# Will this change to a Trainium2 kernel pass its check?

The kernel runs 3 model parts in a row (starcoder3, gmlpb, pe) on the 8 cores of one Trainium2 chip. It is written with Tile and Bass and kept as a source tree under src/, which a build step joins into one file. The check builds it, runs it in the instruction-level simulator with the race detector on, and compares the outputs with a reference. The source before the change passes.

## The change

~~~diff
--- a/src/pe/mlp.py
+++ b/src/pe/mlp.py
@@ -8,9 +8,11 @@
         pe.wait(s.m["e", "w_up"], *(s.m["eh2", t] for t in range(TILES)))
         for k in range(8):
             last = pe.e.matmul(ps[:, :T], lhsT=s.ew["w_up"][:, k, m * 128 : (m + 1) * 128], rhs=s.eh2[:, k], start=k == 0, stop=k == 7)
+            if (m, k) == (1, 3):
+                s.m["spread"] = next(spread)
         blocks.append((b, ps[:, :T], pe.mark(last)))
-        if m < 2:
-            s.m["spread"] = next(spread)
+        if m == 0:
+            next(spread)
     rstd, shift = s.espread[:, 0], s.espread[:, 1]
     dve.wait(*s.m["spread"], s.m["egw"])
     for m, (b, ps, done) in enumerate(blocks):
~~~

## Review

The diff moves one step of the generator spread in src/pe/mlp.py: the second of up's two now falls inside block 1 after k equal to 3, while the first still follows block 0, now as a bare next. What does the whole function around the hunk look like, and where are spread, ps, b and pe.mark set?

~~~text
$ cat -n src/pe/mlp.py | sed -n '1,60p'
1	from src.common.fold import window
2	from src.common.kit import ALU, ACT
3	from src.pe.config import PIECES, T, TILES
4	def up(s, ring, spread):
5	    pe, act, dve, blocks = s.pe, s.act, s.dve, []
6	    for m in range(4):
7	        b, ps = ring.take(pe)
8	        pe.wait(s.m["e", "w_up"], *(s.m["eh2", t] for t in range(TILES)))
9	        for k in range(8):
10	            last = pe.e.matmul(ps[:, :T], lhsT=s.ew["w_up"][:, k, m * 128 : (m + 1) * 128], rhs=s.eh2[:, k], start=k == 0, stop=k == 7)
11	        blocks.append((b, ps[:, :T], pe.mark(last)))
12	        if m < 2:
13	            s.m["spread"] = next(spread)
14	    rstd, shift = s.espread[:, 0], s.espread[:, 1]
15	    dve.wait(*s.m["spread"], s.m["egw"])
16	    for m, (b, ps, done) in enumerate(blocks):
17	        i, tmp = s.etmp.take(dve)
18	        dve.wait(done)
19	        for c in [slice(128 * t, 128 * t + 128) for t in range(TILES)] if m == 3 else [slice(0, T)]:
20	            x = dve.mark(dve.e.tensor_tensor(tmp[:, 0, c], ps[:, c], rstd[:, c], ALU.mult))
21	            dve.wait(x)
22	            last = dve.mark(dve.e.scalar_tensor_tensor(tmp[:, 1, c], shift[:, c], s.egw[:, m, 0:1], tmp[:, 0, c], ALU.mult, ALU.add))
23	            act.wait(last)
24	            mark = act.mark(act.e.activation(s.ehid[:, m, c], tmp[:, 1, c], ACT.Gelu_apprx_tanh, bias=s.egw[:, m, 1:2], scale=1.0))
25	            s.m["ehid", c.start // 128] = mark
26	        ring.give(b, x)
27	        s.etmp.give(i, mark)
28	def scale(s):
29	    dve = s.dve
30	    dve.wait(s.m["e", "w_down"], s.m["els_m"], s.m["eb_down"])
31	    for k in range(4):
32	        s.m["e", "w_down"] = dve.mark(dve.e.tensor_tensor(s.ew["w_down"][:, k], s.ew["w_down"][:, k], s.elm, ALU.mult))
33	    s.m["ebd"] = dve.mark(dve.e.tensor_tensor(s.ebd, s.ebd, s.elm[:48], ALU.mult))
34	def residual(s):
35	    x = s.ex2s.rearrange("p R f -> p (R f)")
36	    s.dve.wait(s.m["ex2s"], s.m["ebd"])
37	    s.m["ex2b"] = s.dve.mark(s.dve.e.tensor_tensor(x, x, s.ebd, ALU.add))
38	def down(s, ring):
39	    pe, marks = s.pe, []
40	    for j, c in enumerate(PIECES):
41	        for t in range(TILES):
42	            b, ps = ring.take(pe)
43	            ps = ps[:, : c.stop - c.start]
44	            pe.wait(s.m["e", "w_down"], s.m["ehid", t])
45	            for k in range(4):
46	                last = pe.e.matmul(ps, lhsT=s.ehid[:, k, t * 128 : (t + 1) * 128], rhs=s.ew["w_down"][:, k, c], start=k == 0, stop=k == 3)
47	            done = pe.mark(last)
48	            clock = s.dve if t % 2 else s.act
49	            clock.wait(done, *s.m["block1_over"])
50	            out = s.epart[:, t, c]
51	            mark = clock.mark(clock.e.copy(out, ps) if clock is s.act else clock.e.tensor_copy(out, ps))
52	            ring.give(b, mark)
53	            marks.append(mark)
54	        s.m["egot", j] = s.exchange.scatter(f"edn{j}", s.egot[:, :, c], s.epart[:, :, c], "R (S p) i f -> S (R p) i f", marks)
55	def seed(s, ring):
56	    s.m["y2"] = []
57	    for c in PIECES:
58	        b, ps = ring.take(s.pe)
59	        s.pe.wait(s.m["ex2b"], s.m["comb"])
60	        s.pe.e.matmul(ps[:48, : c.stop - c.start], lhsT=s.c["ident"][:48, :48], rhs=s.ex2s.rearrange("p R f -> p (R f)")[:, c], start=True, stop=False)
~~~

The lines show block 0 still ending with pe.mark at line 11 before a next, and line 15 waiting on s.m spread; they do not show where spread and ring come from. Where do the generator, espread and s.m spread occur in src/?

~~~text
$ grep -rnE spread src
src/pe/mlp.py:4:def up(s, ring, spread):
src/pe/mlp.py:13:            s.m["spread"] = next(spread)
src/pe/mlp.py:14:    rstd, shift = s.espread[:, 0], s.espread[:, 1]
src/pe/mlp.py:15:    dve.wait(*s.m["spread"], s.m["egw"])
src/pe/order.py:76:    spread = out.statistics(s, [B(5), B(6)])
src/pe/order.py:80:    mlp.up(s, B(1, 2, 3, 4), spread)
src/pe/plan.py:20:    s.espread = under(f.at_ - f.first, "espread", [128, 2, T])
src/pe/out.py:57:    steps = norm.spread(s, vals, s.ehilo, s.erows, s.espread, rings)
src/common/norm.py:37:def spread(s, vals, hilo, rows, out, rings):
~~~

The generator is norm.spread in src/common/norm.py line 37, made in out.statistics at src/pe/out.py line 57 and handed over at src/pe/order.py lines 76 and 80. What does each step of norm.spread emit, on which engine, and what does it yield?

~~~text
$ cat -n src/common/norm.py | sed -n '1,60p'
1	from src.common.kit import I32, ALU, AX, EPS
2	SEED, C0, C1 = float(0x5F1FFFF9), 1.68191391, 0.703952253
3	def root(s, v, y, ready):
4	    s.dve.wait(ready)
5	    s.pool.wait(s.dve.mark(s.dve.e.tensor_scalar(v, v, EPS, None, ALU.add)), s.m["half"])
6	    half = s.half[v.base_partition() : v.base_partition() + v.shape[0], : v.shape[1]]
7	    return s.pool.mark(s.pool.e.tensor_tensor(y, v, half, ALU.pow))
8	def rsqrt1(s, v, y, t, w):
9	    d = s.dve
10	    chain = lambda ins: d.wait(d.mark(ins))
11	    d.e.tensor_scalar(w[:, 0:1], v, -C1, -C1 * EPS, ALU.mult, ALU.add)
12	    d.e.tensor_scalar(w[:, 1:2], v, -0.5, -0.5 * EPS, ALU.mult, ALU.add)
13	    chain(d.e.tensor_scalar(v, v, EPS, None, ALU.add))
14	    chain(d.e.tensor_scalar(t.bitcast(I32), v.bitcast(I32), 1, None, ALU.logical_shift_right))
15	    chain(d.e.tensor_scalar(y.bitcast(I32), t.bitcast(I32), -1.0, SEED, ALU.mult, ALU.add))
16	    for i, c0 in enumerate((C0, 1.5)):
17	        chain(d.e.tensor_scalar(t, y, w[:, i : i + 1], y, ALU.mult, ALU.mult))
18	        chain(d.e.scalar_tensor_tensor(y, t, c0, y, ALU.add, ALU.mult))
19	def finish1(s, got, c, width, arrived):
20	    d = s.dve
21	    d.wait(arrived)
22	    chain = lambda ins: d.wait(d.mark(ins))
23	    chain(d.e.tensor_reduce(c[:, 0:2], got.rearrange("p R t -> p t R"), AX.X, ALU.add))
24	    chain(d.e.tensor_scalar(c[:, 0:2], c[:, 0:2], 1.0 / width, None, ALU.mult))
25	    chain(d.e.scalar_tensor_tensor(c[:, 2:3], c[:, 0:1], c[:, 0:1], c[:, 1:2], ALU.mult, ALU.subtract))
26	    chain(d.e.tensor_scalar(c[:, 2:3], c[:, 2:3], -1.0, 0.0, ALU.mult, ALU.max))
27	    rsqrt1(s, c[:, 2:3], c[:, 3:4], c[:, 4:5], c[:, 5:7])
28	def finish(s, got, tot, small, n, width, arrived):
29	    d = s.dve
30	    d.wait(arrived)
31	    d.wait(d.mark(d.e.tensor_reduce(tot, got.rearrange("p R i t -> p i t R"), AX.X, ALU.add)))
32	    d.wait(d.mark(d.e.tensor_scalar(tot, tot, 1.0 / width, None, ALU.mult)))
33	    var, y, t = (small[:, i, :n] for i in range(3))
34	    d.wait(d.mark(d.e.tensor_tensor(t, tot[:, :, 0], tot[:, :, 0], ALU.mult)))
35	    d.wait(d.mark(d.e.tensor_tensor(var, tot[:, :, 1], t, ALU.subtract)))
36	    d.wait(root(s, var, y, d.mark(d.e.tensor_scalar(var, var, 0.0, None, ALU.max))))
37	def spread(s, vals, hilo, rows, out, rings):
38	    dve, pe, act, tiles = s.dve, s.pe, s.act, vals.shape[1]
39	    dve.wait(dve.mark(dve.e.tensor_copy(hilo[:, :, :, 0], vals)))
40	    split = dve.mark(dve.e.tensor_tensor(hilo[:, :, :, 1], vals, hilo[:, :, :, 0], ALU.subtract))
41	    marks, n = [split, split], tiles * 128
42	    def evacuate(j, last, dst, src, b):
43	        clock = (dve, act)[j]
44	        clock.wait(pe.mark(last))
45	        marks[j] = clock.mark(clock.e.tensor_copy(dst, src) if clock is dve else clock.e.copy(dst, src))
46	        rings[j].give(b, marks[j])
47	    yield
48	    for j in range(2):
49	        b, ps = rings[j].take(pe)
50	        pe.wait(split)
51	        for t in range(tiles):
52	            last = pe.e.matmul(ps[:2, t * 128 : (t + 1) * 128], lhsT=hilo[:, t, j], rhs=s.c["ident"], start=True, stop=True)
53	        evacuate(j, last, rows[:, j], ps[:2, :n], b)
54	    yield
55	    for j in range(2):
56	        b, ps = rings[j].take(pe)
57	        pe.wait(marks[j])
58	        evacuate(j, pe.e.matmul(ps[:, :n], lhsT=s.c["ones"][:2, :], rhs=rows[:, j], start=True, stop=True), out[:, j], ps[:, :n], b)
59	    yield marks
~~~

The generator is made in out.statistics, which src/pe/out.py line 57 showed. Which rings does it receive, and does out.statistics itself advance or wrap the generator before handing it to mlp.up?

~~~text
$ cat -n src/pe/out.py | sed -n '25,75p'
25	    s.m["ex2s"] = s.exchange.scatter("ex2", s.ex2s, s.ex2, "R (S p) i f -> S (i p) R f", [s.m["ex2", t] for t in range(TILES)])
26	def send_x2(s, t, ring):
27	    pe, g, c = s.pe, s.vec_at[N + "g_m"], slice(128 * t, 128 * t + 128)
28	    b, ps = ring.take(pe)
29	    pe.wait(s.m["ex2", t])
30	    done = pe.mark(pe.e.transpose(half(ps)[:, :128], s.ex2[:, t], s.c["ident"]))
31	    s.dve.wait(done)
32	    gain = s.vec_cols[:, g : g + 8][:, s.ds(s.pid["dve"], 1)]
33	    mark = s.dve.mark(s.dve.e.tensor_scalar(s.ehown[:, c], half(ps)[:, :128], gain, None, ALU.mult))
34	    ring.give(b, mark)
35	    s.m["eh2", t] = s.exchange.gather(f"eh{t}", s.eh2[:, :, c], s.ehown[:, c], "R p t -> S p R t", [mark])
36	def weight_sums(s, ring):
37	    pe, dve, g = s.pe, s.dve, s.vec_at[N + "g_m"]
38	    both = s.vec_cols[:, g : g + 16].rearrange("p (v k) -> p k v", v=2)
39	    ready = dve.mark(dve.e.tensor_copy(s.egb, both))
40	    b, ps = ring.take(pe)
41	    pe.wait(ready, s.m["e", "w_up"])
42	    for m in range(4):
43	        for k in range(8):
44	            last = pe.e.matmul(ps[:, 2 * m : 2 * m + 2], lhsT=s.ew["w_up"][:, k, m * 128 : (m + 1) * 128], rhs=s.egb[:, k], start=k == 0, stop=k == 7)
45	    done = pe.mark(last)
46	    dve.wait(done)
47	    dve.wait(dve.mark(dve.e.tensor_copy(s.egw, ps[:, :8].rearrange("p (m v) -> p m v", m=4))))
48	    ring.give(b, (dve, dve.n))
49	    u = s.vec_at[N + "b_up"]
50	    s.m["egw"] = dve.mark(dve.e.tensor_tensor(s.egw[:, :, 1], s.egw[:, :, 1], s.vec_cols[:, u : u + 4], ALU.add))
51	def statistics(s, rings):
52	    dve = s.dve
53	    norm.finish(s, s.egot_st, s.etot, s.esmall, TILES, D, s.m["est"])
54	    mean, rstd, vals = s.etot[:, :, 0], s.esmall[:, 1], s.evals
55	    dve.e.tensor_copy(vals[:, :, 0], rstd)
56	    dve.wait(dve.mark(dve.e.scalar_tensor_tensor(vals[:, :, 1], mean, -1.0, rstd, ALU.mult, ALU.mult)))
57	    steps = norm.spread(s, vals, s.ehilo, s.erows, s.espread, rings)
58	    next(steps)
59	    return steps
~~~

Line 58 takes the first yield, so the step after block 0 is the hilo matmuls (norm.py 48-54) and the step at m 1, k 3 the ones matmuls, yielding marks; out.py line 51 takes rings as an argument, which order.py line 76 passes. What do order.py lines around 76 and 80 pass as banks?

~~~text
$ cat -n src/pe/order.py | sed -n '35,92p'
35	    v = qkv.block(s, "w_v", big)
36	    qkv.evacuate(s, "w_q", q, big, small)
37	    qkv.evacuate(s, "w_v", v, big, small)
38	    fill(s, 4)
39	    for u in range(9):
40	        if u < 6:
41	            attend.scores(s, u, sr)
42	            attend.start(s, u, sr)
43	            if u:
44	                fill(s, 3)
45	            else:
46	                own(2, B(1), s.act)
47	                down.send_rows(s, 2)
48	        if 1 <= u < 7:
49	            attend.finish(s, u - 1)
50	        if u == 1:
51	            qkv.turn_v(s, small)
52	        if u in (4, 6, 8):
53	            attend.product(s, u // 2 - 2, mr)
54	            attend.send(s, u // 2 - 2)
55	        if u > 5:
56	            fill(s, (2, 4, 2)[u - 6])
57	        if 2 <= u < 8:
58	            attend.turn(s, u - 2, tr)
59	    s.preload(ACT.Gelu_apprx_tanh)
60	    own_ring, out_ring, x_ring = B(0, 1), B(2, 3), B(4)
61	    fill(s, 5)
62	    down.settle(s)
63	    down.send(s, 4)
64	    out.weight_sums(s, B(4))
65	    enter.add_bias(s)
66	    for t in range(3):
67	        out.tile(s, t, out_ring)
68	        fill(s, 4)
69	        if t < 2:
70	            out.send_x2(s, t, x_ring)
71	    out.send_stats(s)
72	    out.send_x2(s, 2, x_ring)
73	    mlp.scale(s)
74	    own(3, own_ring, s.act)
75	    fill(s, 99)
76	    spread = out.statistics(s, [B(5), B(6)])
77	    down.settle(s)
78	    down.send_rows(s, 3, [s.m["eh2", 2]])
79	    down.send(s, 5, after=s.m["eh2", 2])
80	    mlp.up(s, B(1, 2, 3, 4), spread)
81	    out.send_residual(s)
82	    mlp.residual(s)
83	    own(4, own_ring, s.act)
84	    down.send_rows(s, 4)
85	    mlp.down(s, B(4, 5, 6, 7))
86	    y2_ring = B(2, 3, 4)
87	    mlp.seed(s, y2_ring)
88	    own(5, own_ring)
89	    down.send_rows(s, 5)
90	    for j, clock in enumerate((s.act, s.dve, s.act)):
91	        warm.keep(s, 2, 6)
92	        mlp.own(s, j, y2_ring, clock)
~~~

The generator norm.spread relies on take, and its evacuate helper (norm.py lines 42-46) on mark, wait and give; up also calls pe.mark. Where are mark, wait, take and give defined in src/?

~~~text
$ grep -rnE 'def (mark|wait|take|give|__init__)\b|^class ' src
src/common/clock.py:1:class Count:
src/common/clock.py:2:    def __init__(self, tc, name):
src/common/clock.py:10:class Clock(Count):
src/common/clock.py:11:    def __init__(self, tc, engine, name):
src/common/clock.py:14:    def wait(self, *marks):
src/common/clock.py:25:    def mark(self, ins):
src/common/clock.py:27:class Ring:
src/common/clock.py:28:    def __init__(self, slots):
src/common/clock.py:30:    def take(self, clock):
src/common/clock.py:40:    def give(self, i, *marks):
src/common/arena.py:4:class Arena:
src/common/arena.py:5:    def __init__(self, nc, stack):
src/common/arena.py:21:class Region:
src/common/arena.py:22:    def __init__(self, arena, first, last):
src/common/arena.py:24:    def take(self, name, shape, dtype=BF):
src/common/banks.py:2:class Banks:
src/common/banks.py:3:    def __init__(self, arena):
src/common/banks.py:8:class BankRing:
src/common/banks.py:9:    def __init__(self, banks, ids):
src/common/banks.py:11:    def take(self, clock):
src/common/banks.py:18:    def give(self, i, *marks):
src/common/stream.py:3:class Stream:
src/common/stream.py:4:    def __init__(self, tc, sp):
src/common/state.py:6:class State:
src/common/state.py:7:    def __init__(self, tc, ins, stack):
src/common/exchange.py:5:class Exchange:
src/common/exchange.py:6:    def __init__(self, tc, pool):
src/common/softmax.py:4:class Rings:
src/common/softmax.py:5:    def __init__(self, region, name, width):
src/build.py:43:class Module:
src/build.py:44:    def __init__(self, name):
~~~

Order.py lines 76 and 80 show banks 5 and 6 for the spread and 1 to 4 for up; the grep pointed to src/common/clock.py for mark and wait. Does mark count increments on each instruction, and does a wait hold back an instruction already marked or issued?

~~~text
$ cat -n src/common/clock.py | sed -n '1,45p'
1	class Count:
2	    def __init__(self, tc, name):
3	        self.name, self.sem, self.n = name, tc.alloc_semaphore(name), 0
4	    def add(self, ins, by=1):
5	        ins.then_inc(self.sem, by)
6	        return self.expect(by)
7	    def expect(self, by):
8	        self.n += by
9	        return (self, self.n)
10	class Clock(Count):
11	    def __init__(self, tc, engine, name):
12	        super().__init__(tc, name)
13	        self.e, self.seen = engine, {}
14	    def wait(self, *marks):
15	        for mark in marks:
16	            if mark is None:
17	                continue
18	            if isinstance(mark, list):
19	                self.wait(*mark)
20	                continue
21	            count, n = mark
22	            if self.seen.get(count.name, 0) < n:
23	                self.e.wait_ge(count.sem, n)
24	                self.seen[count.name] = n
25	    def mark(self, ins):
26	        return self.add(ins)
27	class Ring:
28	    def __init__(self, slots):
29	        self.slots, self.credit, self.n = slots, [[] for _ in slots], 0
30	    def take(self, clock):
31	        i, slot, marks = self.open()
32	        clock.wait(*marks)
33	        return i, slot
34	    def open(self):
35	        i = self.n % len(self.slots)
36	        self.n += 1
37	        marks, self.credit[i] = self.credit[i], None
38	        assert marks is not None, "the slot's last readers come later in the program"
39	        return i, self.slots[i], marks
40	    def give(self, i, *marks):
41	        self.credit[i] = [*(self.credit[i] or []), *marks]
~~~

The same grep pointed to src/common/banks.py for the bank rings that order.py's B probably makes. How do take and give place a tile in a bank, and on what does take make the PE wait?

~~~text
$ cat -n src/common/banks.py | sed -n '1,30p'
1	from src.common.kit import BF
2	class Banks:
3	    def __init__(self, arena):
4	        self.ap = [b[:, :] for b in arena.banks]
5	        self.credit = [[] for _ in self.ap]
6	    def ring(self, *ids):
7	        return BankRing(self, ids)
8	class BankRing:
9	    def __init__(self, banks, ids):
10	        self.banks, self.ids, self.n = banks, ids, 0
11	    def take(self, clock):
12	        i = self.ids[self.n % len(self.ids)]
13	        self.n += 1
14	        marks, self.banks.credit[i] = self.banks.credit[i], None
15	        assert marks is not None, "the bank's last reader comes later in the program"
16	        clock.wait(*marks)
17	        return i, self.banks.ap[i]
18	    def give(self, i, *marks):
19	        self.banks.credit[i] = [*(self.banks.credit[i] or []), *marks]
20	def half(bank):
21	    return bank.bitcast(BF)
~~~

Banks.py lines 11-17 hand out whole banks and wait on the last reader; clock.py 14-26 emits waits and counts in program order. The ones matmuls now split block 1's start-to-stop group. What do the libraries say of a group that another bank's start interrupts?

~~~text
$ grep -rnE 'accumulation group|pending.?zero|zero.?region|group_open|open group|interleav.*(matmul|accum|PSUM|bank)|accumulat.*(interrupt|interleav|in flight|pending)' lib/concourse
(library or docs, not printed)
~~~

The chip pages may state too how a split group is treated. Which page of docs/ says what start, stop and accumulation do per PSUM bank when other matmuls come between?

~~~text
$ grep -rnE 'accumulation group|pending.?zero|zero.?region|start=True|start flag|accumulate flag|has_written|interleav' docs
(library or docs, not printed)
~~~

Line 154 of engines/06-advanced-details.md and lines 124 and 126 of memories/02-psum.md confine the bits that a start=True matmul clears on TRN2 to the bank of its output (and there to the partition quadrants it writes). The espread line src/pe/plan.py line 20 uses an overlay, and the copies that write espread are now emitted before k 4 to 7 of block 1. Which tiles share its bytes?

~~~text
$ cat -n src/pe/plan.py | sed -n '1,58p'
1	from src.common import softmax
2	from src.common.clock import Ring
3	from src.common.kit import BF, F32, rows
4	from src.common.plan import region
5	from src.pe.config import N, PIECES, T, D, TILES
6	def place(s):
7	    f, a, c, d, e = region(s, "F"), region(s, "A", 21504), region(s, "C", 6144), region(s, "D"), region(s, "E")
8	    s.ew = {n: e.take("e" + n, [128, k, m]) for n, k, m in (("w_o", 8, 128), ("w_up", 8, 512), ("w_down", 4, D))}
9	    early = region(s, "A", 27648)
10	    s.ew |= {n: early.take("e" + n, [128, 8, 128]) for n in ("w_k", "w_q", "w_v")}
11	    s.all1 = c.take("all1", [128, 4, 512])
12	    s.emixall = c.take("emixall", [128, 8, T])
13	    s.els = c.take("els", [128, 128])
14	    under = lambda x, name, shape, dtype=F32: region(s, "F", x).take(name, shape, dtype)
15	    s.etmp = Ring([region(s, "A", 21504 + 3072 * i).take(f"etmp{i}", [128, 2, T], F32) for i in range(2)])
16	    s.ehT, s.eh2, s.elm = a.take("ehT", [128, 8, T]), a.take("eh2", [128, 8, T]), a.take("elm", [128, D])
17	    s.erows = under(f.at_ - f.first, "erows", [2, 2, T], BF)
18	    s.eq, s.ek, s.evT = (f.take(n, [128, T]) for n in ("eq", "ek", "evT"))
19	    s.ev = f.take("ev", [128, TILES, 128])
20	    s.espread = under(f.at_ - f.first, "espread", [128, 2, T])
21	    s.exn = Ring([f.take(f"exn{i}", [128, 512]) for i in range(3)])
22	    s.epT = Ring([f.take(f"epT{i}", [128, TILES, 2, 128]) for i in range(2)])
23	    s.e_soft = softmax.rings(f, "esm", T)
24	    s.ewide = [None, under(f.at_ - f.first, "ewide1", [128, TILES, 128], BF)]
25	    s.ehown, s.emix = f.take("ehown", [128, T]), f.take("emix", [128, T])
26	    s.ex2, s.exown = f.take("ex2", [128, TILES, 128]), f.take("exown", [128, TILES, 128])
27	    s.ehid, s.ex2s = f.take("ehid", [128, 4, T]), f.take("ex2s", [48, 8, 128])
28	    s.ehn = Ring([f.take(f"ehn{i}", [128, 128]) for i in range(2)])
29	    assert f.at_ - f.first <= 24 * 1024
30	    s.ejunk = region(s, "F", 24 * 1024 + 1792).take("ejunk", [128, 128])
31	    s.epart, s.egot, s.y2 = d.take("epart", [128, TILES, D]), d.take("egot", [128, TILES, D]), d.take("y2", [48, D])
32	    s.ebd = region(s, "E", 18432).take("ebd", [48, D])
33	    s.ebo = region(s, "F", 24 * 1024 + 1536).take("ebo", [128, 128])
34	    s.all2 = [s.nc.dram_tensor(f"all2_{i}", [T, c.stop - c.start], s.y2.dtype) for i, c in enumerate(PIECES)]
35	    s.out1 = s.nc.dram_tensor("out1", [512, 512], s.y2.dtype)
36	    g = region(s, "G", 2304, 4864)
37	    s.ecos, s.esin = g.take("ecos", [128, T]), g.take("esin", [128, T])
38	    s.eraw = [g.take(f"eraw{i}", [128, TILES, 32]) for i in range(2)]
39	    q = region(s, "G", s.xown_byte, s.xown_byte + 4096)
40	    r = region(s, "G", s.xown_byte + 8192, s.q_byte)
41	    s.ewide[0] = r.take("ewide0", [128, TILES, 128])
42	    s.e_rope = [Ring([x.take(f"erope_{n}{i}", [128, T]) for i in range(2)]) for n, x in zip("sab", (q, q, r))]
43	    s.est, s.egot_st, s.etot = q.take("est", [128, TILES, 2], F32), q.take("egot_st", [128, 8, TILES, 2], F32), q.take("etot", [128, TILES, 2], F32)
44	    s.egb, s.egw, s.evals = q.take("egb", [128, 8, 2]), q.take("egw", [128, 4, 2], F32), q.take("evals", [128, TILES, 2], F32)
45	    s.ehilo = q.take("ehilo", [128, TILES, 2, 2])
46	    s.esmall, s.eln = q.take("esmall", [128, 3, TILES], F32), q.take("eln", [128, TILES, 8], F32)
47	def load_early(s, after):
48	    st, ins = s.stream, s.ins
49	    s.m["etab"] = [st.load(r, ins[N + n].rearrange("(p t) w -> p t w", p=128), after) for n, r in zip(("cos", "sin"), s.eraw)]
50	    s.m["ebo"] = st.load(s.ebo, ins[N + "b_o"].partition_broadcast(128))
51	def load(s, names, after):
52	    s.sp.wait(*after)
53	    for n in names:
54	        s.m["e", n] = s.stream.load(s.ew[n], rows(s.ins[N + n]))
55	def load_scale(s, out, name, after):
56	    s.m["e" + name] = s.stream.load(out, s.ins[N + name].partition_broadcast(out.shape[0]), [after])
57	def store_y1(s):
58	    s.m["out1"] = s.stream.load(s.out1[:, :].rearrange("(i p) f -> p i f", p=128), s.all1, [s.m["all1", 0], s.m["all1", 3]])
~~~

Plan.py puts erows and espread in region F (lines 17 and 20), eh2 in region A (line 16) and w_up in region E (line 8), so k 4 to 7 touch neither overlay. Still open: where arena.banks is set, what T is, and which region fixes engine order. Which lines of src/ show these?

~~~text
$ grep -rnE 'banks ?=|\.banks|psum|PSUM|critical|in_order|engines ?=|^T\b|TILES ?=|, T ?=|T, |B = ' src
src/pe/config.py:2:T, D, TILES = 384, 1024, 3
src/pe/mlp.py:3:from src.pe.config import PIECES, T, TILES
src/pe/order.py:7:    B = s.banks.ring
src/pe/plan.py:5:from src.pe.config import N, PIECES, T, D, TILES
src/pe/plan.py:16:    s.ehT, s.eh2, s.elm = a.take("ehT", [128, 8, T]), a.take("eh2", [128, 8, T]), a.take("elm", [128, D])
src/pe/plan.py:34:    s.all2 = [s.nc.dram_tensor(f"all2_{i}", [T, c.stop - c.start], s.y2.dtype) for i, c in enumerate(PIECES)]
src/pe/enter.py:2:from src.common.banks import half
src/pe/enter.py:18:    banks = [r.take(pe) for r in rings]
src/pe/attend.py:2:from src.pe.config import HEAD, T, TILES, UNITS
src/pe/attend.py:12:    s.m["estarted", u] = softmax.start(s, b, ps, T, mark, ring, s.e_soft)
src/pe/attend.py:20:    i, pT, credit = s.epT_now
src/pe/attend.py:26:    slot, pT, _ = s.m["pT", t]
src/pe/qkv.py:2:from src.common.banks import half
src/pe/qkv.py:5:from src.pe.config import N, SCALE, T, TILES
src/pe/qkv.py:22:        s.m["evT"] = dve.mark(dve.e.tensor_scalar(s.evT, ps[:, :T], bias, None, ALU.add))
src/pe/out.py:2:from src.common.banks import half
src/pe/out.py:4:from src.pe.config import N, T, D, TILES
src/schedule.py:3:from src.common.banks import Banks
src/schedule.py:17:        s.banks = Banks(s.arena)
src/schedule.py:21:        with tc.tile_critical(name="all", done=done):
src/schedule.py:64:    done[s.act.sem, s.act.n] = rest + [b[:] for b in s.arena.banks]
src/common/warm.py:2:    ring = s.banks.ring(bank)
src/common/kit.py:3:ALU, ACT, AX = mybir.AluOpType, mybir.ActivationFunctionType, mybir.AxisListType
src/common/kit.py:5:KB = 1024
src/common/arena.py:10:        self.banks = [stack.enter_context(nc.psum_tensor(f"bank{i}", [128, 512], F32)) for i in range(8)]
src/common/banks.py:4:        self.ap = [b[:, :] for b in arena.banks]
src/common/banks.py:10:        self.banks, self.ids, self.n = banks, ids, 0
src/common/banks.py:14:        marks, self.banks.credit[i] = self.banks.credit[i], None
src/common/banks.py:17:        return i, self.banks.ap[i]
src/common/banks.py:19:        self.banks.credit[i] = [*(self.banks.credit[i] or []), *marks]
src/common/rope.py:1:from src.common.banks import half
src/common/exchange.py:48:            engines = 0
src/common/softmax.py:1:from src.common.banks import half
src/common/softmax.py:3:from src.common.kit import F32, ALU, ACT, AX
src/gmlp/pos.py:1:from src.common.banks import half
src/gmlp/order.py:6:    ring, big = s.banks.ring(1, 2), s.banks.ring(3, 4, 0)
src/gmlp/order.py:25:        gate.mix(s, b, s.banks.ring(1, 2, 3, 4))
src/gmlp/order.py:34:        gate.seed(s, b, s.banks.ring(0), x, ready)
src/gmlp/order.py:42:        ready = gate.leave(s, b, s.banks.ring(1, 2, 3), out)
src/gmlp/gate.py:1:from src.common.banks import half
(55 lines in all)
~~~

The grep showed T at 384, eight PSUM tensors of 128 by 512 F32 in arena.py line 10, B as s.banks.ring in order.py line 7, and tile_critical in schedule.py line 21; that call passes name and done and no engine list, so kept order is likely, not read. Does the changed kernel pass the check?

## Verdict

1. Change: out.py 58 takes the first yield. After block 0 the hilo matmuls (norm.py 48-54) still run, and their None yield is dropped. The ones matmuls (55-59) now fall inside block 1 after k 3, and m["spread"] still gets marks.
2. Before, both pairs stood between groups. Heaviest risk: block 1's open sum is disturbed. Up uses banks 1 to 4, the spread 5 and 6 (order.py 76, 80). arena.py 10 makes each 128 by 512 F32, 2048 bytes per partition, and T is 384. On TRN2 a start=True matmul clears bits in the bank of its output alone, in the quadrants it writes (memories/02-psum.md 124-127), so block 1's sum likely stays whole. The simulator's group check was not opened.
3. Cycle: inside block 1 the PE waits for marks of the row copies and for bank credits. Those copies wait for hilo marks emitted earlier (norm.py 44-46), none for block 1. The DVE's wait for block 1 (mlp.py 18) is emitted later. No cycle if program order holds; schedule.py 21 opens tile_critical with no engine list, and its rule on order was not read.
4. Counts: clock.py 4-9 and 25 number in emission order. Block 1's mark now follows the ones marks, and line 18 waits for that larger number. Closed.
5. Overlay: espread and erows lie in F, eh2 in A, w_up in E (plan.py 7-20). Matmuls k 4 to 7 lose order against espread's write, but do not touch F. Region bounds were not opened, so likely closed.

Forecast: passes.

## The check

~~~text
tile_stack_starcoder3_gmlpb_pe.py: 40 modules, 1909 lines
Relative error of output 0 in the simulator: 5.431e-03
Relative error of output 1 in the simulator: 8.131e-03
Relative error of output 2 in the simulator: 9.059e-03
1 passed
~~~

## What the pass rests on

The changed kernel passed with relative errors of at most 9.059e-03; the pass does not show why. The bank choice 5 and 6 beside block 1's open sum in bank 2 is the likely ground. What does lib/concourse say of a start on a bank with an unfinished group, by names such as has_written?

~~~text
$ grep -rnE 'has_written|psum.?group|unfinished|group.*(not|never).*(stop|closed)|missing stop|stop=True' lib/concourse
(library or docs, not printed)
~~~

For the simulator's treatment of a restarted group there is also the page memories/02-psum.md, which says the simulator needs stop to close a group. Which lines of that page tell what the simulator does with a start in an open group?

~~~text
$ grep -rnE 'simulator|interp|CoreSim|race|close the group|open' docs/trainium-docs/memories/02-psum.md
(library or docs, not printed)
~~~

The library search did not show the simulator's rule, but memories/02-psum.md did: lines 166-169 give clearing per bank and 32-partition quadrant, and an error if a matmul with start=True meets, in its bank and quadrant, an earlier group that no stop=True has closed; a matmul with skip_group_check=True is exempt and opens no group. With banks.py 12 giving block 1 bank 2, does that rule catch the ones matmul placed there?

The ones matmuls may stand between k 3 and k 4 of block 1 because they write banks 5 and 6, while block 1's open sum lies in bank 2, the second of up's ring. On TRN2 a start=True matmul clears bits in no bank but that of its output (memories/02-psum.md), so the sum keeps its bits. The patch keeps all waits, counts and program order and moves the target of the ones matmuls, and with it the source of the copies to espread, to bank 2. Each begins with start=True, so the first should meet block 1's unclosed group there; without that check the partial sum would likely be lost.

~~~diff
--- a/src/common/norm.py
+++ b/src/common/norm.py
@@ -55,6 +55,7 @@
     for j in range(2):
         b, ps = rings[j].take(pe)
         pe.wait(marks[j])
+        ps = s.banks.ap[2]
         evacuate(j, pe.e.matmul(ps[:, :n], lhsT=s.c["ones"][:2, :], rhs=rows[:, j], start=True, stop=True), out[:, j], ps[:, :n], b)
     yield marks
 
~~~

The build should succeed. The simulator should stop at the first ones matmul with the group check's error, a start=True in bank 2 while block 1's accumulation group is still open; likely no race report comes first.

~~~text
tile_stack_starcoder3_gmlpb_pe.py: 40 modules, 1910 lines
E   concourse.bass_interp.WorkerFailure: Worker process crashed during simulation: 2 (exit code 1), 3 (exit code 1), 4 (exit code 1), 5 (exit code 1), 7 (exit code 1), 8 (exit code 1)
E   Worker 2 raised RuntimeError: I-24265: start=True matmul into bank2 clears the has_written bits of its PSUM bank on partitions 0-127 while an accumulation group is still open there (no stop=True yet): that group's next start=False matmul would overwrite its partial sums instead of accumulating
E   caused by RuntimeError: in instruction I-24265: OpDebugInfo(OpDebugInfoData { op_name: None, tensorizer_id: None, filename: Some("tile_stack_starcoder3_gmlpb_pe.py"), lineno: Some(498), bass_funcname: Some("common_norm__spread"), kernel_name: Some("test_tile_stack_starcoder3_gmlpb_pe:timed_kernel"), 
E   (The other workers' errors are in this exception's `raised`, and on stderr.)
1 failed
~~~

## Why

In src/pe/mlp.py the second of up's two spread steps now runs inside block 1, between its k 3 and k 4 matmuls. That block's sum lies in bank 2, the second of the ring B(1, 2, 3, 4), while src/pe/order.py line 76 gives the spread banks 5 and 6, so the start=True of its ones matmuls does not fall in the open group's bank. The changed kernel passed. With those matmuls and the source of their copies moved to bank 2, worker 2 raised an error at I-24265: start=True into bank2 while an accumulation group was still open there. The runs do not isolate the waits, counts or overlay. In these kernels the ones matmuls held in banks 5 and 6, after block 1's group or inside it, and failed in bank 2 while that group was open.

Read before the verdict: src/pe/mlp.py:1-60, src/common/norm.py:1-60, src/pe/out.py:25-75, src/pe/order.py:35-92, src/common/clock.py:1-45, src/common/banks.py:1-30, src/pe/plan.py:1-58.
